# Will this change to a Trainium2 kernel pass its check?

The kernel runs 3 model parts in a row (switch, bloom560, glmedge) on the 8 cores of one Trainium2 chip. It is written with Tile and Bass and kept as a source tree under src/, which a build step joins into one file. The check builds it, runs it in the instruction-level simulator with the race detector on, and compares the outputs with a reference. The source before the change passes.

## The change

~~~diff
--- a/src/common/exchange.py
+++ b/src/common/exchange.py
@@ -13,19 +13,21 @@
     for arm in k.tc.SwitchCoreId([mybir.EngineType.SP], n=128):
         if arm.logical % 8 == 0:
             work()
-def to_rank0(k, part, every, place):
+def to_rank0(k, moves):
     tc = k.tc
-    with tc.collective(replica_groups=CORES, shared_outs=[every], sems=1, stream=part.tensor.name) as cc:
+    with tc.collective(replica_groups=CORES, shared_outs=[every for _, every, _ in moves], sems=len(moves), stream=moves[0][0].tensor.name) as cc:
         for arm in tc.SwitchCoreId([mybir.EngineType.Pool], n=128):
             rank = arm.logical % 8
             if rank:
                 peer = get_cc_xor_peer_info(arm.logical, rank, node_id_4=arm.node_id_4)
                 route = dict(pid=peer.peer_pid, routing_id=peer.peer_routing_id, dma_engine_mask=peer.peer_dma_mask)
-                cc.remote_dma(place(rank), part, remote_sem=cc.sems[0], **route)
+                for (part, _, place), sem in zip(moves, cc.sems):
+                    cc.remote_dma(place(rank), part, remote_sem=sem, **route)
                 continue
             cc.wait_entry_barrier(synchronizes=[])
             masks = [get_cc_xor_peer_info(arm.logical ^ r, r, node_id_4=arm.node_id_4).peer_dma_mask for r in range(1, 8)]
-            cc.wait_inc(cc.sems[0], sum(mask.bit_count() for mask in masks), acquire=[every])
+            for (_, every, _), sem in zip(moves, cc.sems):
+                cc.wait_inc(sem, sum(mask.bit_count() for mask in masks), acquire=[every])
 class Rows:
     def __init__(self, k, tile, every, out):
         self.k, self.tile, self.through_hbm = k, tile, every is None
@@ -35,14 +37,17 @@
         self.k.nc.sync.dma_start(out=self.rows[:, :, 0, :], in_=self.tile[:])
     def send(self):
         every, hbm = self.every, self.through_hbm
-        to_rank0(self.k, self.tile[:], every[:, :, :], (lambda rank: every[rank, :, :]) if hbm else (lambda rank: every[:, rank, :]))
+        to_rank0(self.k, [(self.tile[:], every[:, :, :], (lambda rank: every[rank, :, :]) if hbm else (lambda rank: every[:, rank, :]))])
     def store(self, blocks):
         for b in blocks:
             rows = slice(32 * b, 32 * b + 32)
             part = self.every[1:, rows, :].rearrange("r j f -> j r f") if self.through_hbm else self.every[rows, 1:, :]
             self.k.nc.sync.dma_start(out=self.rows[b, :, 1:, :], in_=part)
-def blocks_to_rank0(k, tile, every, out):
-    k.nc.sync.dma_start(out=out[0:16, :], in_=tile[0:16, :])
-    to_rank0(k, tile[0:16, :], every[:, :], lambda rank: every[16 * rank : 16 * rank + 16, :])
-    on_rank0(k, lambda: k.nc.sync.dma_start(out=out[16:, :], in_=every[16:, :]))
+def blocks_to_rank0(k, tiles, out):
+    sync = k.nc.sync
+    place = lambda every: lambda rank: every[16 * rank : 16 * rank + 16, :]
+    for tile, _, cols in tiles:
+        sync.dma_start(out=out[0:16, cols], in_=tile[0:16, :])
+    to_rank0(k, [(tile[0:16, :], every[:, :], place(every)) for tile, every, _ in tiles])
+    on_rank0(k, lambda: [sync.dma_start(out=out[16:, cols], in_=every[16:, :]) for _, every, cols in tiles])
 
--- a/src/glmedge/mlp.py
+++ b/src/glmedge/mlp.py
@@ -1,5 +1,6 @@
 from src.common.arena import BF
 from src.common.kernel import ACTF, ALU
+from src.common.order import finished
 from src.glmedge.config import FT, KT
 BANKS = (0, 1, 2, 7)
 def fold(k, loaded, name, tiles):
@@ -61,14 +62,18 @@
             last = nc.tensor.matmul(a.bank(BANKS[n]), a.hid3[:, m, :], a.wd3[:, m, 512 * n : 512 * n + 512], start=False, stop=m == FT - 1)
         eng, c, copy = (nc.vector, k.dve, nc.vector.tensor_copy) if n % 2 else (nc.scalar, k.act, nc.scalar.copy)
         pe.wait(eng, pe(last))
-        c(copy(a.part3[:, 512 * n : 512 * n + 512], a.bank(BANKS[n])))
-def add_up(k):
+        c(copy((a.part3_1 if n // 2 else a.part3_0)[:, 512 * (n % 2) : 512 * (n % 2) + 512], a.bank(BANKS[n])))
+        if n == 1:
+            finished(k, k.act, "part3_0")
+            finished(k, k.dve, "part3_0")
+def add_up(k, half):
     nc, a, pe = k.nc, k.a, k.pe
-    for n in range(4):
-        cols, out = slice(512 * n, 512 * n + 512), a.bank(BANKS[n])[0:16, :]
-        tick = pe(nc.tensor.matmul(out, a.same16[:], a.parts3[:, cols], start=True, stop=True))
+    parts, y2 = ((a.parts3_0, a.y2_0), (a.parts3_1, a.y2_1))[half]
+    for n in range(2):
+        cols, out = slice(512 * n, 512 * n + 512), a.bank(BANKS[2 * half + n])[0:16, :]
+        tick = pe(nc.tensor.matmul(out, a.same16[:], parts[:, cols], start=True, stop=True))
         eng, c, copy = (nc.vector, k.dve, nc.vector.tensor_copy) if n % 2 else (nc.scalar, k.act, nc.scalar.copy)
         pe.wait(eng, tick)
-        c(copy(a.y2b[0:16, cols], out))
+        c(copy(y2[0:16, cols], out))
     return tick
 
--- a/src/glmedge/plan.py
+++ b/src/glmedge/plan.py
@@ -2,9 +2,9 @@
 PLAN = {
     **stack(WO2, ("w3g", [2, 8, 768], BF), ("w3u", [2, 8, 768], BF), end=A0 + 22_016),
     **stack(WU2, ("wd3", [6, 2048], BF)),
-    **stack(A0 + 22_016, ("part3", [2048], BF), ("parts3", [2048], BF)),
+    **stack(A0 + 22_016, ("part3_0", [1024], BF), ("part3_1", [1024], BF), ("parts3_0", [1024], BF), ("parts3_1", [1024], BF)),
     **stack(A0 + 22_016, ("z4", [1024], BF)),
-    **stack(WU2 + 24_576, ("y2all", [2048], BF), ("y1all", [8, 1024], BF), ("y2b", [2048], BF)),
+    **stack(WU2 + 24_576, ("y2all_0", [1024], BF), ("y2all_1", [1024], BF), ("y1all", [8, 1024], BF), ("y2_0", [1024], BF), ("y2_1", [1024], BF)),
     **stack(A0 + 30_208, ("hid3", [6, 128], BF), ("gate3", [768], F32), ("x4", [8, 128], BF), ("junk3", [512], BF), end=A0 + 38_400),
     **stack(A0 + 45_088, ("x4n", [1024], BF)),
     **stack(
--- a/src/glmedge/sections.py
+++ b/src/glmedge/sections.py
@@ -1,15 +1,15 @@
-from src.common.order import section
+from src.common.order import finished, section
 from src.common.warm import touch, warm
 from src.glmedge import mlp
 def feed(k):
     with section(
         k, "glm_mlp",
         pe="ps w3g w3u x4n x4 own3 y1b hid3 wd3 zeros ident",
-        act="ps zeros gate3 part3 x4",
-        dve="ps gate3 hid3 part3",
+        act="ps zeros gate3 part3_1 x4",
+        dve="ps gate3 hid3 part3_1",
     ):
         k.nc.scalar.preload_act_table_set("silu_and_others")
-        touched = touch(k, pe="w3g own3 y1b", act="x4 gate3 part3", spare=4)
+        touched = touch(k, pe="w3g own3 y1b", act="x4 gate3 part3_0", spare=4)
         mlp.residual(k)
         warm(k, 3, 11)
         turned = mlp.turn(k)
@@ -17,8 +17,11 @@
         warm(k, 3, 3)
         mlp.down(k, mlp.gate_up(k, turned, touched))
 def finish(k):
-    with section(k, "glm_sum", pe="ps same16 parts3 zeros", act="ps zeros y2b", dve="ps y2b"):
-        touch(k, pe="same16", act="y2b", spare=4)
-        warm(k, 3, 12)
-        k.pe.wait(k.nc.sync, mlp.add_up(k))
+    with section(k, "glm_sum", pe="ps same16 parts3_0 parts3_1 zeros", act="ps zeros y2_1", dve="ps y2_1"):
+        touch(k, pe="same16", act="y2_0", spare=4)
+        warm(k, 3, 4)
+        mlp.add_up(k, 0)
+        finished(k, k.act, "y2_0")
+        finished(k, k.dve, "y2_0")
+        k.pe.wait(k.nc.sync, mlp.add_up(k, 1))
 
--- a/src/schedule.py
+++ b/src/schedule.py
@@ -28,8 +28,8 @@
         y1.send()
         glm.feed(k)
         on_rank0(k, lambda: (y0.store(range(4)), y1.own(), y1.store(range(2))))
-        exchange(k, [(a.parts3[:], a.part3[:])], rearrange="R (S j) f -> S (R j) f", sizes=dict(j=16))
+        exchange(k, [(a.parts3_0[:], a.part3_0[:]), (a.parts3_1[:], a.part3_1[:])], rearrange="R (S j) f -> S (R j) f", sizes=dict(j=16))
         glm.finish(k)
         on_rank0(k, lambda: y1.store(range(2, 4)))
-        blocks_to_rank0(k, a.y2b, a.y2all, k.outs[2])
+        blocks_to_rank0(k, [(a.y2_0, a.y2all_0, slice(0, 1024)), (a.y2_1, a.y2all_1, slice(1024, 2048))], k.outs[2])
 
~~~

## Review

The change splits part3, parts3, y2b and y2all in halves and adds calls of finished. Which files of src name these tiles, finished, exchange or blocks_to_rank0?

~~~text
$ grep -rnE 'part3|parts3|y2b|y2all|finished|blocks_to_rank0|to_rank0|def exchange|exchange\(' src
src/bloom560/sections.py:4:from src.common.order import finished, section
src/bloom560/sections.py:21:        finished(k, k.dve, "z2t", "ps")
src/bloom560/sections.py:61:        finished(k, k.dve, "own3")
src/bloom560/sections.py:63:        finished(k, k.pe, *(f"wu2_{i}" for i in range(8)))
src/bloom560/sections.py:71:        finished(k, k.dve, *"ps st2 mv2 shift2 z3 h3t gm2f bm2f junk3 r3 strip3 w3g z4".split())
src/switch/sections.py:5:from src.common.order import finished, section
src/switch/sections.py:103:        finished(k, k.dve, "flag")
src/switch/sections.py:112:        finished(k, k.act, "sent")
src/switch/sections.py:113:        finished(k, k.dve, "sent")
src/schedule.py:2:from src.common.exchange import Rows, blocks_to_rank0, exchange, on_rank0
src/schedule.py:12:        exchange(k, [(a.got1[:], a.mix1[:])], rearrange=HEADS)
src/schedule.py:14:        exchange(k, [(a.sent_in[:], a.sent[:])], rearrange=ROWS, sizes=dict(j=16))
src/schedule.py:17:        exchange(k, [(a.back_in[:], a.back[:])], rearrange=ROWS, sizes=dict(j=16))
src/schedule.py:21:        exchange(k, [(out[:].rearrange("p r k t -> p r (k t)"), a.z2t[:, c, :, :].rearrange("p k t -> p (k t)")) for c, out in halves], repeat="R p f -> S p R f")
src/schedule.py:24:        exchange(k, [(a.got2[:], a.mix2[:])], rearrange=HEADS)
src/schedule.py:27:        exchange(k, [(a.x4n[:], a.z4[1:32:2, :])], repeat="R j f -> S (R j) f")
src/schedule.py:31:        exchange(k, [(a.parts3[:], a.part3[:])], rearrange="R (S j) f -> S (R j) f", sizes=dict(j=16))
src/schedule.py:34:        blocks_to_rank0(k, a.y2b, a.y2all, k.outs[2])
src/common/order.py:16:def finished(k, counter, *names):
src/common/exchange.py:5:def exchange(k, parts, **pattern):
src/common/exchange.py:16:def to_rank0(k, part, every, place):
src/common/exchange.py:38:        to_rank0(self.k, self.tile[:], every[:, :, :], (lambda rank: every[rank, :, :]) if hbm else (lambda rank: every[:, rank, :]))
src/common/exchange.py:44:def blocks_to_rank0(k, tile, every, out):
src/common/exchange.py:46:    to_rank0(k, tile[0:16, :], every[:, :], lambda rank: every[16 * rank : 16 * rank + 16, :])
src/glmedge/sections.py:8:        act="ps zeros gate3 part3 x4",
src/glmedge/sections.py:9:        dve="ps gate3 hid3 part3",
src/glmedge/sections.py:12:        touched = touch(k, pe="w3g own3 y1b", act="x4 gate3 part3", spare=4)
src/glmedge/sections.py:20:    with section(k, "glm_sum", pe="ps same16 parts3 zeros", act="ps zeros y2b", dve="ps y2b"):
src/glmedge/sections.py:21:        touch(k, pe="same16", act="y2b", spare=4)
src/glmedge/mlp.py:64:        c(copy(a.part3[:, 512 * n : 512 * n + 512], a.bank(BANKS[n])))
src/glmedge/mlp.py:69:        tick = pe(nc.tensor.matmul(out, a.same16[:], a.parts3[:, cols], start=True, stop=True))
src/glmedge/mlp.py:72:        c(copy(a.y2b[0:16, cols], out))
src/glmedge/front.py:3:from src.common.order import finished
src/glmedge/front.py:18:    finished(k, dve, "y1b")
src/glmedge/front.py:23:    finished(k, act, "y1b")
src/glmedge/plan.py:5:    **stack(A0 + 22_016, ("part3", [2048], BF), ("parts3", [2048], BF)),
src/glmedge/plan.py:7:    **stack(WU2 + 24_576, ("y2all", [2048], BF), ("y1all", [8, 1024], BF), ("y2b", [2048], BF)),
~~~

finished is defined in src/common/order.py line 16 and the tiles are used in src/glmedge and src/schedule.py. What do section and finished do with the names and the counters?

~~~text
$ cat -n src/common/order.py | sed -n '1,60p'
1	from contextlib import contextmanager
2	class Counter:
3	    def __init__(self, tc, name, engine):
4	        self.sem, self.engine, self.n = tc.alloc_semaphore(name), engine, 0
5	        self.seen = {}
6	    def __call__(self, ins, by=1):
7	        ins.then_inc(self.sem, by)
8	        self.n += by
9	        return self.n
10	    def wait(self, engine, tick):
11	        if tick > self.seen.get(engine, 0):
12	            engine.wait_ge(self.sem, tick)
13	            self.seen[engine] = tick
14	    def reset(self):
15	        self.n, self.seen = 0, {}
16	def finished(k, counter, *names):
17	    k.early.setdefault((counter.sem, counter.n), []).extend(getattr(k.a, x)[:] for x in names)
18	@contextmanager
19	def section(k, name, **uses):
20	    counters = dict(pe=k.pe, act=k.act, dve=k.dve, pool=k.pool)
21	    for c in counters.values():
22	        c.reset()
23	    k.stream.reset()
24	    k.early, done = {}, {}
25	    with k.tc.tile_critical(name=name, done=done):
26	        yield
27	        for which, names in uses.items():
28	            c = counters[which]
29	            assert c.n, (name, which)
30	            done.setdefault((c.sem, c.n), []).extend(getattr(k.a, x)[:] for x in names.split())
31	        for key, tensors in (*k.early.items(), *k.stream.done.items()):
32	            done.setdefault(key, []).extend(tensors)
~~~

section merges k.early into done keyed by semaphore and count. The exchange helpers are in src/common/exchange.py. How does exchange carry several parts, and which engines and semaphores does it use?

~~~text
$ cat -n src/common/exchange.py | sed -n '1,48p'
1	from concourse import mybir
2	from concourse.replica_groups import get_cc_xor_peer_info
3	from src.common.arena import BF
4	from src.common.kernel import CORES
5	def exchange(k, parts, **pattern):
6	    sent = k.nc.gpsimd.remote_dma_broadcast_local_sem_inc * len(parts)
7	    with k.tc.collective(replica_groups=CORES, shared_outs=[out for out, _ in parts], sems=len(parts) + 1) as cc:
8	        for (out, in_), sem in zip(parts, cc.sems):
9	            inc = cc.remote_dma_broadcast_einops(out, in_, remote_sem=sem, local_sem=cc.sems[-1], **pattern)
10	            cc.wait_inc(sem, inc, acquire=[out])
11	        cc.wait_inc(cc.sems[-1], sent, acquire_for_writing=[in_ for _, in_ in parts], block_collective=True)
12	def on_rank0(k, work):
13	    for arm in k.tc.SwitchCoreId([mybir.EngineType.SP], n=128):
14	        if arm.logical % 8 == 0:
15	            work()
16	def to_rank0(k, part, every, place):
17	    tc = k.tc
18	    with tc.collective(replica_groups=CORES, shared_outs=[every], sems=1, stream=part.tensor.name) as cc:
19	        for arm in tc.SwitchCoreId([mybir.EngineType.Pool], n=128):
20	            rank = arm.logical % 8
21	            if rank:
22	                peer = get_cc_xor_peer_info(arm.logical, rank, node_id_4=arm.node_id_4)
23	                route = dict(pid=peer.peer_pid, routing_id=peer.peer_routing_id, dma_engine_mask=peer.peer_dma_mask)
24	                cc.remote_dma(place(rank), part, remote_sem=cc.sems[0], **route)
25	                continue
26	            cc.wait_entry_barrier(synchronizes=[])
27	            masks = [get_cc_xor_peer_info(arm.logical ^ r, r, node_id_4=arm.node_id_4).peer_dma_mask for r in range(1, 8)]
28	            cc.wait_inc(cc.sems[0], sum(mask.bit_count() for mask in masks), acquire=[every])
29	class Rows:
30	    def __init__(self, k, tile, every, out):
31	        self.k, self.tile, self.through_hbm = k, tile, every is None
32	        self.every = k.nc.dram_tensor(f"{tile.name}_all", [8, 128, tile.shape[1]], BF) if self.through_hbm else every
33	        self.rows = out[:, :].rearrange("(b r j) f -> b j r f", b=4, r=8)
34	    def own(self):
35	        self.k.nc.sync.dma_start(out=self.rows[:, :, 0, :], in_=self.tile[:])
36	    def send(self):
37	        every, hbm = self.every, self.through_hbm
38	        to_rank0(self.k, self.tile[:], every[:, :, :], (lambda rank: every[rank, :, :]) if hbm else (lambda rank: every[:, rank, :]))
39	    def store(self, blocks):
40	        for b in blocks:
41	            rows = slice(32 * b, 32 * b + 32)
42	            part = self.every[1:, rows, :].rearrange("r j f -> j r f") if self.through_hbm else self.every[rows, 1:, :]
43	            self.k.nc.sync.dma_start(out=self.rows[b, :, 1:, :], in_=part)
44	def blocks_to_rank0(k, tile, every, out):
45	    k.nc.sync.dma_start(out=out[0:16, :], in_=tile[0:16, :])
46	    to_rank0(k, tile[0:16, :], every[:, :], lambda rank: every[16 * rank : 16 * rank + 16, :])
47	    on_rank0(k, lambda: k.nc.sync.dma_start(out=out[16:, :], in_=every[16:, :]))
~~~

exchange issues a broadcast and then a wait_inc for each part in turn, and only its last wait_inc has block_collective=True, while to_rank0 passes stream and sems to tc.collective. Open hazards are: overlapping tiles in the arena, lost waits of touch, early release through finished, semaphore counts of two moves, a blocked Pool queue. Which file of lib/concourse defines the collective object with wait_entry_barrier and wait_inc?

~~~text
$ grep -rnE 'wait_entry_barrier|acquire_for_writing|block_collective' lib/concourse
(library or docs, not printed)
~~~

Where do the docs speak of done=?

~~~text
$ grep -rnE 'done=|manual_schedule|tile_critical|stream=|acquire=|shared_outs|sems=' docs
(library or docs, not printed)
~~~

The greps placed collective code in lib/concourse/tile.py and the done= rules in docs 02-tile.md, from line 118. Which accesses does Tile order at the entry of a section with done= and which must the body order itself?

~~~text
$ cat -n docs/trainium-docs/programming-models/02-tile.md | sed -n '118,178p'
(library or docs, not printed)
~~~

For a section with done=, 02-tile.md (lines 153 and 168-170) has a body instruction held behind earlier work on its tensors, as far as its operands show them, and keeps a later access that depends on what the body did with a listed tile behind that tile's value; order inside the body is the kernel's. The grep in lib pointed to lib/concourse/tile.py lines 607 to 806 for the collective's waits.

~~~text
$ cat -n lib/concourse/tile.py | sed -n '600,679p'
(library or docs, not printed)
~~~

The same grep pointed to lines 680 to 806 of lib/concourse/tile.py for wait_inc. Where does wait_inc hold the Pool queue?

~~~text
$ cat -n lib/concourse/tile.py | sed -n '680,759p'
(library or docs, not printed)
~~~

tile.py (lines 745-754) says that a wait_inc without block_collective, a kept semaphore aside, executes nothing itself. What do touch and warm write and read, in which bank?

~~~text
$ cat -n src/common/warm.py | sed -n '1,40p'
1	from src.common.kernel import ACTF
2	def warm(k, bank, n):
3	    out = k.a.bank(bank) if isinstance(bank, int) else bank
4	    for _ in range(n):
5	        k.nc.tensor.matmul(out, k.a.zeros[:, 0:128], k.a.zeros[:], start=True, stop=True)
6	def touch(k, pe="", act="", dve="", bank=7, spare=6):
7	    nc, column = k.nc, k.a.first_column
8	    for name in pe.split():
9	        nc.tensor.matmul(k.a.bank(bank)[0:1, 0:1], column(name), k.a.zeros[:, 0:1], start=True, stop=True)
10	    for names, eng, c, row in ((act, nc.scalar, k.act, 0), (dve, nc.vector, k.dve, 32)):
11	        cells = [column(name) for name in names.split()] + [k.a.bank(spare)[row : row + 1, 0:1]]
12	        for cell in cells:
13	            rows = slice(0, 128) if cell.shape[0] == 128 else slice(row, row + 1)
14	            last = eng.activation(cell, k.a.zeros[rows, 0:1], ACTF.Copy) if eng is nc.scalar else eng.memset(cell, 0.0)
15	        c.wait(eng, c(last))
16	    return k.dve.n
~~~

The moved tiles keep the extents of part3, parts3, y2all, y1all and y2b if stack packs them in order. How does stack in src/common/arena.py pack and bound the tiles, and what does Arena check of overlapping plans?

~~~text
$ cat -n src/common/arena.py | sed -n '1,50p'
1	from concourse import mybir
2	BF, F32, I32 = mybir.dt.bfloat16, mybir.dt.float32, mybir.dt.int32
3	SIZE = {BF: 2, F32: 4, I32: 4}
4	BYTES = 210_944
5	W0 = 0
6	WD2, WU2, WO2, WQ2 = 0, 65_536, 131_072, 147_456
7	A0 = 158_208
8	C0 = 206_848
9	def nbytes(free, dtype):
10	    n = SIZE[dtype]
11	    for x in free:
12	        n *= x
13	    return n
14	class Arena:
15	    def __init__(self, tc, *plans):
16	        nc = tc.nc
17	        nc.alloc_sbuf_tensor("arena", [128, BYTES], mybir.dt.uint8)
18	        base = nc.sbuf_base - BYTES
19	        self.plan = {}
20	        for plan in plans:
21	            for name, (offset, free, dtype) in plan.items():
22	                assert name not in self.plan and offset % 32 == 0 and offset + nbytes(free, dtype) <= BYTES, name
23	                self.plan[name] = (offset, free, dtype)
24	                setattr(self, name, nc.alloc_sbuf_tensor_at(name, [128, *free], dtype, offset=base + offset))
25	        self.ps = nc.alloc_psum_tensor("ps", [128, 4096], F32)
26	    def first_column(self, name):
27	        column = getattr(self, name)[:]
28	        while len(column.shape) > 2:
29	            column = column[:, 0]
30	        return column[:, 0:1]
31	    def bank(self, b, n=1, dtype=F32):
32	        view = self.ps[:, 512 * b : 512 * (b + n)]
33	        return view if dtype == F32 else view.bitcast(dtype)
34	def stack(base, *items, end=BYTES):
35	    plan, at = {}, base
36	    for name, free, dtype in items:
37	        plan[name] = (at, free, dtype)
38	        at += -(-nbytes(free, dtype) // 32) * 32
39	    assert at <= end, (items[-1][0], at, end)
40	    return plan
~~~

stack rounds each tile to 32 bytes, so the halves keep the former extents: part3 and parts3 together end at A0+30208 and y2_1 ends at WU2+49152. The open point is where other tiles are placed on A0, WU2 and WO2. Which plan lines and kernel lines name these bases?

~~~text
$ grep -rnE 'WU2|A0 \+|WO2|collective|num_sem|alloc_semaphore|TileContext' src
src/bloom560/plan.py:1:from src.common.arena import A0, BF, F32, W0, WD2, WO2, WQ2, WU2, stack
src/bloom560/plan.py:4:    **{f"wu2_{c}": (WU2 + 8192 * c, [4096], BF) for c in range(8)},
src/bloom560/plan.py:5:    **stack(WO2, ("wo2", [8, 1024], BF)),
src/bloom560/plan.py:7:    **stack(WU2 + 16_384, ("wext2", [3, 6, 128], BF), end=WU2 + 21_504),
src/bloom560/plan.py:9:    **stack(W0 + 57_344, ("alibi2", [2, 1024], F32), end=WU2),
src/bloom560/plan.py:13:        ("vt2", [1024], BF), ("v2", [8, 2, 65], BF), ("nat2", [4, 64], BF), end=A0 + 22_016,
src/bloom560/plan.py:15:    **stack(A0 + 22_016, ("zall2_0", [8, 6, 64], BF), ("zall2_1", [8, 6, 64], BF), ("mix2", [8, 128], BF), ("got2", [8, 128], BF)),
src/bloom560/plan.py:16:    **stack(A0 + 22_016, ("hid2", [32, 128], BF), ("h3t", [8, 128], BF), ("z3", [1024], BF)),
src/bloom560/plan.py:17:    **stack(A0 + 38_944, ("y1b", [1024], BF), ("brow2", [2, 1024], BF), end=A0 + 45_088),
src/bloom560/plan.py:19:        A0 + 47_136,
src/bloom560/plan.py:21:        ("gm2", [8], BF), ("bm2", [8], BF), ("gm2f", [8], F32), ("bm2f", [8], F32), ("negm2", [16], F32), ("rec2", [8], F32), ("bias2", [4], F32), ("st2", [4, 6], F32), ("mv2", [2], F32), ("shift2", [1], F32), end=A0 + 48_160,
src/switch/plan.py:1:from src.common.arena import A0, BF, F32, I32, WD2, WU2, stack
src/switch/plan.py:4:N0 = WU2 + 37_376
src/switch/plan.py:6:    **stack(E0, ("w_e_gate", [6, 1536], BF), ("w_e_up", [6, 1536], BF), ("w_e_down", [12, 768], BF), end=WU2),
src/switch/plan.py:8:    **stack(N0 + 11_520, ("wo1", [8, 768], BF), end=WU2 + 65_536),
src/switch/plan.py:9:    **stack(WU2 + 28_672, ("xo", [768], BF)),
src/switch/plan.py:10:    **stack(WU2 + 30_720, ("bias_a", [1920], BF), ("bias_b", [1408], BF), end=N0),
src/switch/plan.py:13:    **stack(WU2 + 24_576, ("pt1", [2, 1024], BF)),
src/switch/plan.py:14:    **stack(A0 + 45_088, ("qf1", [1024], BF), end=A0 + 48_160),
src/switch/plan.py:15:    **stack(A0 + 24_576, ("qa1", [1024], BF), ("k1", [1024], BF), ("v1", [8, 2, 65], BF), ("qb1", [512], BF), ("mix1", [8, 128], BF), ("got1", [8, 128], BF)),
src/switch/plan.py:17:        A0 + 35_872,
src/switch/plan.py:21:    **stack(WU2 + 21_504, ("junk_v", [768], BF), ("junk_s", [768], BF)),
src/switch/plan.py:25:        ("back", [2, 768], BF), ("relu1", [2, SLOTS], F32), end=A0 + 22_016,
src/switch/plan.py:28:        A0 + 48_160,
src/switch/plan.py:29:        ("r1", [8], F32), ("negm1", [12], F32), ("rec1", [4], F32), ("rr", [8], F32), ("rhl", [2], BF), end=A0 + 48_640,
src/switch/plan.py:33:    A0 + 18_912,
src/switch/plan.py:35:    ("fhid", [128], BF), ("fgate", [1], F32), ("fterm", [2, 768], BF), end=A0 + 35_872,
src/switch/plan.py:38:    WU2 + 61_184,
src/switch/plan.py:44:    ("rank", [8], F32), ("val", [2, 2], F32), ("nrow", [2], F32), ("nrowb", [2], BF), ("cnt", [64], F32), ("selg", [2, 128], BF), ("ncmax", [12], F32), ("flag", [2], I32), end=WU2 + 65_536,
src/common/arena.py:6:WD2, WU2, WO2, WQ2 = 0, 65_536, 131_072, 147_456
src/common/stream.py:5:        self.ring = [tc.alloc_semaphore(f"load{i}") for i in range(RING)]
src/common/order.py:4:        self.sem, self.engine, self.n = tc.alloc_semaphore(name), engine, 0
src/common/exchange.py:7:    with k.tc.collective(replica_groups=CORES, shared_outs=[out for out, _ in parts], sems=len(parts) + 1) as cc:
src/common/exchange.py:11:        cc.wait_inc(cc.sems[-1], sent, acquire_for_writing=[in_ for _, in_ in parts], block_collective=True)
src/common/exchange.py:18:    with tc.collective(replica_groups=CORES, shared_outs=[every], sems=1, stream=part.tensor.name) as cc:
src/glmedge/plan.py:1:from src.common.arena import A0, BF, F32, WO2, WU2, stack
src/glmedge/plan.py:3:    **stack(WO2, ("w3g", [2, 8, 768], BF), ("w3u", [2, 8, 768], BF), end=A0 + 22_016),
src/glmedge/plan.py:4:    **stack(WU2, ("wd3", [6, 2048], BF)),
src/glmedge/plan.py:5:    **stack(A0 + 22_016, ("part3", [2048], BF), ("parts3", [2048], BF)),
src/glmedge/plan.py:6:    **stack(A0 + 22_016, ("z4", [1024], BF)),
(46 lines in all)
~~~

The former tenants of A0+22016 onward include zall2_0, zall2_1, mix2, got2, hid2, h3t and z3 in src/bloom560/plan.py, z4 in the glmedge plan, and qa1, k1 and v1 in src/switch/plan.py (line 15, from A0+24576). What does the last bloom section list as released for them, and when?

~~~text
$ cat -n src/bloom560/sections.py | sed -n '40,75p'
40	        load.load_down(k, range(4))
41	        attention.attention(k, biases)
42	def feed(k):
43	    nc = k.nc
44	    with section(
45	        k, "bloom_mlp",
46	        pe="ps zeros ones brow2 ident y0b got2 wo2 z3 h3t hid2 y1b " + " ".join(f"wd2_{i}" for i in range(8)),
47	        act="ps zeros mv2 shift2 z3 h3t gm2f bm2f hid2 cols r3",
48	        dve="g3 g3f w3u",
49	    ):
50	        gain = glm_load.load_gain(k)
51	        touch(k, pe="wo2 wu2_0 wu2_3 wu2_6 wu2_2 wu2_7 wd2_0 wd2_1", act="hid2", dve="z3 h3t")
52	        rest(k, "mix2")
53	        late = load.load_down(k, range(4, 8))
54	        outproj.begin(k)
55	        warm(k, 2, 7)
56	        ticks = outproj.project(k)
57	        k.pe.wait(nc.sync, ticks[-1])
58	        loaded = glm_load.load_gate_up(k) | {"g": gain}
59	        ready = outproj.norm(k, ticks)
60	        glm_front.own_rows(k)
61	        finished(k, k.dve, "own3")
62	        gelu = mlp.up(k, ready)
63	        finished(k, k.pe, *(f"wu2_{i}" for i in range(8)))
64	        k.pe.wait(nc.sync, k.pe.n)
65	        glm_load.load_down(k)
66	        nc.scalar.preload_act_table_set(LN_EXP)
67	        glm_mlp.fold(k, loaded, "gate", range(8))
68	        done = mlp.down(k, gelu, late)
69	        warm(k, 3, 10)
70	        glm_front.scale(k, *glm_front.round_rows(k, done))
71	        finished(k, k.dve, *"ps st2 mv2 shift2 z3 h3t gm2f bm2f junk3 r3 strip3 w3g z4".split())
72	        glm_mlp.fold(k, loaded, "up", range(8))
~~~

bloom_mlp lists z4 on dve, hid2 on pe and act, and wu2_0 to wu2_7 on pe; the other former tenants were not followed. Both loops give each part or move a slot of its own. The send total rises by one broadcast and one point-to-point send per peer, and a REBASE resets descriptor rings according to tile.py line 656; the capacity of these rings stays open. Does the changed kernel pass the check?

## Verdict

1. The change splits part3, parts3, y2b and y2all by columns, lists part3_0 and y2_0 early and gives each half its own send and slot.
2. Memory: stack (arena.py 34-40) packs the halves into the former extents. Aliases z4 and hid2 (A0+22016) and wu2 are listed in bloom_mlp (sections.py 46-47, 63, 71). part3_1 and y2_1 have no touch; by 02-tile.md line 153 the instructions that write them in these done= sections still wait for earlier work on them, and line 154 extends this, at a section's edges, to tensors that alloc_sbuf_tensor_at placed on shared bytes under different names.
3. Early release: part3_0 is listed at act and dve counts taken after the column blocks n = 0 and 1 are copied; y2_0 after add_up(0). Touch writes precede these on act, so the listed values cover the writes. Second halves carry the final counts; no tensor is left out of done.
4. Counts: exchange gives each half a slot and waits on its last slot for the local increments of both broadcasts; to_rank0 announces on rank 0, per slot, the sum of the masks' bit counts.
5. Queues: the wait between the two broadcasts executes nothing on Pool; the blocking one follows both sends. No cycle was found.
6. Heaviest risk: the capacity of the descriptor rings between REBASEs, whose number was not shown; likely not reached.

Forecast: passes.

## The check

~~~text
tile_stack_switch_bloom560_glmedge.py: 40 modules, 1715 lines
Relative error of output 0 in the simulator: 4.361e-03
Relative error of output 1 in the simulator: 7.084e-03
Relative error of output 2 in the simulator: 8.276e-03
1 passed
~~~

## What the pass rests on

The kernel passed, with output 2 off by 8.276e-03. Safety rests likely most on the two counts listed for part3_0, as the first broadcast may now start before glm_mlp ends. What does the race detector's stub in lib/concourse/race_detector.pyi say of remote reads and of orders?

~~~text
$ grep -rnE 'remote|happens|clock|RaceCondition|read|order' lib/concourse/race_detector.pyi
(library or docs, not printed)
~~~

The stub grep concerns the detector, not the exact lines of the changed down and add_up. Do the two finished lines for part3_0 stand at n equal to 1 as in the change?

~~~text
$ cat -n src/glmedge/mlp.py | sed -n '56,79p'
56	        k.nc.tensor.matmul(a.bank(BANKS[n]), a.own3[0:32, :], a.y1b[0:32, 512 * (n % 2) : 512 * (n % 2) + 512], start=True, stop=False)
57	def down(k, hid):
58	    nc, a, pe = k.nc, k.a, k.pe
59	    for n in range(4):
60	        for m in range(FT):
61	            k.dve.wait(nc.tensor, hid[m // 4])
62	            last = nc.tensor.matmul(a.bank(BANKS[n]), a.hid3[:, m, :], a.wd3[:, m, 512 * n : 512 * n + 512], start=False, stop=m == FT - 1)
63	        eng, c, copy = (nc.vector, k.dve, nc.vector.tensor_copy) if n % 2 else (nc.scalar, k.act, nc.scalar.copy)
64	        pe.wait(eng, pe(last))
65	        c(copy((a.part3_1 if n // 2 else a.part3_0)[:, 512 * (n % 2) : 512 * (n % 2) + 512], a.bank(BANKS[n])))
66	        if n == 1:
67	            finished(k, k.act, "part3_0")
68	            finished(k, k.dve, "part3_0")
69	def add_up(k, half):
70	    nc, a, pe = k.nc, k.a, k.pe
71	    parts, y2 = ((a.parts3_0, a.y2_0), (a.parts3_1, a.y2_1))[half]
72	    for n in range(2):
73	        cols, out = slice(512 * n, 512 * n + 512), a.bank(BANKS[2 * half + n])[0:16, :]
74	        tick = pe(nc.tensor.matmul(out, a.same16[:], parts[:, cols], start=True, stop=True))
75	        eng, c, copy = (nc.vector, k.dve, nc.vector.tensor_copy) if n % 2 else (nc.scalar, k.act, nc.scalar.copy)
76	        pe.wait(eng, tick)
77	        c(copy(y2[0:16, cols], out))
78	    return tick
~~~

The stub showed RaceCondition as the detector's exception and clocks carried with remote DMAs; mlp.py lines 66 to 68 list part3_0 under act and dve once n is 1. Lines 63 to 65 put the copy of columns 512 to 1023 on dve. Does the first broadcast race with that copy once its dve count is no longer listed?

Line 68 of src/glmedge/mlp.py lists the dve count at which columns 512 to 1023 of part3_0 have been written. After a section with done=, Tile holds code that depends on what the body did with a listed tile until all counts listed for the tile are reached (02-tile.md, lines 147 and 153), so the first broadcast of exchange, issued on Pool, waits for both copies. Without line 68 only the act count stays listed for part3_0, and it covers the copy of columns 0 to 511. The broadcast's read is then likely not ordered with the vector engine's copy of line 65, which should be a data race within a core.

~~~diff
--- a/src/glmedge/mlp.py
+++ b/src/glmedge/mlp.py
@@ -65,7 +65,7 @@
         c(copy((a.part3_1 if n // 2 else a.part3_0)[:, 512 * (n % 2) : 512 * (n % 2) + 512], a.bank(BANKS[n])))
         if n == 1:
             finished(k, k.act, "part3_0")
-            finished(k, k.dve, "part3_0")
+            pass
 def add_up(k, half):
     nc, a, pe = k.nc, k.a, k.pe
     parts, y2 = ((a.parts3_0, a.y2_0), (a.parts3_1, a.y2_1))[half]
~~~

Likely a data race: the build should succeed, and the race detector should raise RaceCondition on part3_0, between the vector engine's copy of line 65 and the Pool broadcast's read.

~~~text
tile_stack_switch_bloom560_glmedge.py: 40 modules, 1715 lines
E   concourse.bass_interp.WorkerRaceCondition: Worker process crashed during simulation: 1 (exit code 1), 6 (exit code 1)
E   Worker 6 raised bass_rust.RaceCondition: Single-core race (core 5)
E   READ(timed_kernel/part3_0_240) without proper synchronization with prior op WRITE(timed_kernel/part3_0_240) which is DVE instruction #288, but this READ is only synchronized with DVE instructions through #287.
E   Prior Instruction I-3601 : DVE TensorCopy wait:S[DMAHOSTGEN3_88]>=32 out=[dt.bfloat16@timed_kernel/part3_0_240_set+512:[[1024, 128], [1, 512]]] in=[dt.float32@ps_set+512:[[4096, 128], [1, 512]]]  update:S[dve]++1 layer=timed_kernel
E   Current Instruction I-3737 :  PL RemoteDMABroadcastHostgenTriggerAnt wait:S[monotonic_255]>=R[Pool_monotonic_255_cnt] out=[dt.bfloat16@timed_kernel/parts3_0_242_set:[[1024, 128], [1, 1024]]] in=[dt.bfloat16@timed_kernel/part3_0_240_set:[[1024, 128], [1, 1024]]] contiguous_bytes=2048 remote_sem=128 remote_sem_name=collective_7_88 local_sem_update=SyncUpdate(sync_type='semaphore', id=122, ant_name='collective_1_88', update_mode='sem-add-imm', update_value=16, update_reg=None) src_stride_d=4194304 src_stride_i=262144 src_stride_j=0 dst_stride_s=4194304 dst_stride_i=262144 dst_stride_j=0 dim_i=16 dim_j=1 dst_shared=False cce=0 cce_dtype=0 replica_group_size=8 port_peer_only=False  layer=timed_kernel
E   Prior WRITE AP: PhysicalAccessPattern(ap=[[1024, 128], [1, 512]], offset=512, dtype=dt.bfloat16, dynamic_ap_info=None, memref='timed_kernel/part3_0_240', memsetref='timed_kernel/part3_0_240_set', shape_register=None, bass_ap=None)
E   Current READ AP: PhysicalAccessPattern(ap=[[1024, 16], [1, 1024]], offset=0, dtype=dt.bfloat16, dynamic_ap_info=None, memref='timed_kernel/part3_0_240', memsetref='timed_kernel/part3_0_240_set', shape_register=None, bass_ap=None)
E   Shadow view of prior WRITE:1933
E   Shadow view of current READ:1947
E   Prior Instruction Traceback:
E     File "test_sim_stack_switch_bloom560_glmedge.py", line 1161, in test_tile_stack_switch_bloom560_glmedge
E       _rtest()
E     File "test_sim_stack_switch_bloom560_glmedge.py", line 867, in test_tile_stack_switch_bloom560_glmedge
E       _ret = tile_stack_switch_bloom560_glmedge_kernel(tc, ins, outs)
E     File "src/main.py:29, in tile_stack_switch_bloom560_glmedge_kernel
E       schedule__run(k)
E     File "src/schedule.py:29, in schedule__run
E       glmedge_sections__feed(k)
E     File "src/glmedge/sections.py:18, in glmedge_sections__feed
E       glmedge_mlp__down(k, glmedge_mlp__gate_up(k, turned, touched))
E     File "src/glmedge/mlp.py:65, in glmedge_mlp__down
E       c(copy((a.part3_1 if n // 2 else a.part3_0)[:, 512 * (n % 2) : 512 * (n % 2) + 512], a.bank(glmedge_mlp__BANKS[n])))
E   Current Instruction Traceback:
E     File "test_sim_stack_switch_bloom560_glmedge.py", line 1161, in test_tile_stack_switch_bloom560_glmedge
E       _rtest()
E     File "test_sim_stack_switch_bloom560_glmedge.py", line 867, in test_tile_stack_switch_bloom560_glmedge
E       _ret = tile_stack_switch_bloom560_glmedge_kernel(tc, ins, outs)
E     File "src/main.py:29, in tile_stack_switch_bloom560_glmedge_kernel
E       schedule__run(k)
E     File "src/schedule.py:31, in schedule__run
E       common_exchange__exchange(k, [(a.parts3_0[:], a.part3_0[:]), (a.parts3_1[:], a.part3_1[:])], rearrange="R (S j) f -> S (R j) f", sizes=dict(j=16))
E     File "src/common/exchange.py:9, in common_exchange__exchange
E       inc = cc.remote_dma_broadcast_einops(out, in_, remote_sem=sem, local_sem=cc.sems[-1], **pattern)
E     File "concourse/tile.py", line 989, in remote_dma_broadcast_einops
E     File "concourse/bass.py", line 830, in remote_dma_broadcast_einops
E   caused by RuntimeError: in instruction I-3737: OpDebugInfo(OpDebugInfoData { op_name: None, tensorizer_id: None, filename: Some("tile_stack_switch_bloom560_glmedge.py"), lineno: Some(139), bass_funcname: Some("common_exchange__exchange"), kernel_name: Some("test_tile_stack_switch_bloom560_glmedge:timed_kernel"), 
E   (The other workers' errors are in this exception's `raised`, and on stderr.)
1 failed
~~~

## Why

In src/glmedge/mlp.py, down fills part3_0 with two copies: act writes columns 0 to 511 and dve writes columns 512 to 1023. Lines 67 and 68 list part3_0 under both counters once n is 1, and the first Pool broadcast of exchange reads it; so listed, the check passed. With line 68 alone taken away, the detector raised RaceCondition on core 5: the read was synchronized with DVE instructions through #287, while the copy from line 65 was #288. That run isolates the dve count for part3_0; the act count, the y2_0 counts and the collective slots were not isolated.

Where act and dve each wrote part of the tile that a broadcast then read, listing the counts of both engines held, for part3 before the change and for part3_0 after it, and dropping the dve count for part3_0 failed.

Read before the verdict: src/common/order.py:1-60, src/common/exchange.py:1-48, docs/trainium-docs/programming-models/02-tile.md:118-178, lib/concourse/tile.py:600-679, lib/concourse/tile.py:680-759, src/common/warm.py:1-40, src/common/arena.py:1-50, src/bloom560/sections.py:40-75.
